# Will this change to a Trainium2 kernel pass its check?

The kernel runs 3 model parts in a row (wan, longf, mobilellm) on the 8 cores of one Trainium2 chip. It is written with Tile and Bass and kept as a source tree under src/, which a build step joins into one file. The check builds it, runs it in the instruction-level simulator with the race detector on, and compares the outputs with a reference. The source before the change passes.

## The change

~~~diff
--- a/src/schedule.py
+++ b/src/schedule.py
@@ -38,8 +38,6 @@
     consts.build(kit)
     begin(kit)
     norm.measure(kit)
-    norm.run(kit)
-    norm.rope_tables(kit)
     qkv.queries(kit)
     qkv.keys(kit)
     qkv.values(kit)
--- a/src/wan/norm.py
+++ b/src/wan/norm.py
@@ -45,51 +45,54 @@
             s.finish(dve, sb["x_half1"])
             s.finish(act, sb["ln_stat"], sb["eps6"])
             s.finish(s.pe, sb["heat"], kit.ps[1])
-def run(kit):
-    nc, sb = kit.nc, kit.sb
-    with section(kit, "wan norm turned") as s:
-        pe, dve, act = s.pe, s.dve, s.act
-        turned, emptied = {}, {}
-        def turn(b, k):
-            j = 12 * b + k
-            p = kit.bank16(j % 4)[:, 0:256]
-            if j >= 4:
-                pe.after(*emptied[j - 4])
-            for a in range(2):
-                last = nc.tensor.transpose(p[:, a * 128:(a + 1) * 128], tile(kit, 2 * b + a)[:, k * 128:(k + 1) * 128], sb["ident"][:])
-            turned[j] = pe.did(last)
-        def modulate(b, k):
-            j = 12 * b + k
-            p, out = kit.bank16(j % 4)[:, 0:256], sb[f"h_t{b}"][:, k, :]
-            scale, shift = sb["mod"][:, 12 + k:13 + k], sb["mod"][:, k:k + 1]
-            line = act if k % 5 in (0, 2) else dve
-            line.after(pe, turned[j])
-            if line is dve:
-                n = dve.did(nc.vector.tensor_scalar(out=out, in0=p, scalar1=scale, scalar2=shift, op0=ALU.mult, op1=ALU.add))
-            else:
-                n = act.did(nc.scalar.activation(out, p, ACT.Identity, scale=scale, bias=shift))
-            emptied[j] = (line, n)
-            if k >= C.KT - 4:
-                s.finish(line, sb[f"h_t{b}"])
+class Turned:
+    def __init__(self, kit, s):
+        self.kit, self.s, self.turned, self.emptied = kit, s, {}, {}
+    def begin(self):
+        kit, s = self.kit, self.s
         warm(kit, s, 4, 14)
         ready = mod.apply_first(kit, s, kit.bank(7)[:, 0:24])
-        act.after(dve, ready)
-        dve.after(dve, ready)
-        s.refill(dve, ready, "w_cq1")
-        for k in range(3):
-            turn(0, k)
-        for j in range(24):
-            modulate(j // 12, j % 12)
-            if j + 3 < 24:
-                turn((j + 3) // 12, (j + 3) % 12)
-        s.finish(pe, sb["x_half0"], sb["x_half1"], sb["ident"], sb["halves"], sb["mod_a_rows"], sb["heat"], kit.ps[2])
-        s.finish(dve, sb["mod"], sb["vecs"], kit.ps[0], kit.ps[1], kit.ps[3])
-        s.finish(act, kit.ps[1], kit.ps[0])
-def rope_tables(kit):
+        s.act.after(s.dve, ready)
+        s.dve.after(s.dve, ready)
+        s.refill(s.dve, ready, "w_cq1")
+    def psum(self, b, k):
+        return self.kit.bank16(4 * b + k % 4)[:, 0:256]
+    def turn(self, b, k):
+        kit, pe = self.kit, self.s.pe
+        if k >= 4:
+            pe.after(*self.emptied[b, k - 4])
+        for a in range(2):
+            last = kit.nc.tensor.transpose(self.psum(b, k)[:, a * 128:(a + 1) * 128], tile(kit, 2 * b + a)[:, k * 128:(k + 1) * 128], kit.sb["ident"][:])
+        self.turned[b, k] = pe.did(last)
+    def modulate(self, b, k):
+        nc, sb, line, p = self.kit.nc, self.kit.sb, self.s.act if k % 5 in (0, 2) else self.s.dve, self.psum(b, k)
+        scale, shift, out = sb["mod"][:, 12 + k:13 + k], sb["mod"][:, k:k + 1], sb[f"h_t{b}"][:, k, :]
+        line.after(self.s.pe, self.turned[b, k])
+        if line is self.s.dve:
+            n = line.did(nc.vector.tensor_scalar(out=out, in0=p, scalar1=scale, scalar2=shift, op0=ALU.mult, op1=ALU.add))
+        else:
+            n = line.did(nc.scalar.activation(out, p, ACT.Identity, scale=scale, bias=shift))
+        self.emptied[b, k] = (line, n)
+        self.s.touch(line, 4 * b + k % 4)
+    def run(self, b, ahead, step):
+        for k in range(C.KT + ahead):
+            if k < C.KT:
+                self.turn(b, k)
+                step()
+            if k >= ahead:
+                self.modulate(b, k - ahead)
+    def wait(self, b):
+        for line in (self.s.act, self.s.dve):
+            self.s.pe.after(line, max(n for (tiles, _), (by, n) in self.emptied.items() if tiles == b and by is line))
+    def finish(self):
+        s, sb = self.s, self.kit.sb
+        s.finish(s.pe, sb["x_half0"], sb["x_half1"], sb["ident"], sb["halves"], sb["mod_a_rows"], sb["heat"])
+        s.finish(s.dve, sb["mod"], sb["vecs"], sb["h_t0"], sb["h_t1"])
+        s.finish(s.act, sb["h_t0"], sb["h_t1"])
+def rope_tables(kit, s):
     nc, sb = kit.nc, kit.sb
-    with section(kit, "wan rotary tables") as s:
-        for a in range(2):
-            s.dve.did(nc.vector.tensor_copy(sb["cos2"][:, :, :, a], sb["cos"][:]))
-            s.dve.did(nc.vector.tensor_scalar(out=sb["sin2"][:, :, :, a], in0=sb["sin"][:], scalar1=-1.0 if a == 0 else 1.0, scalar2=None, op0=ALU.mult))
-        s.finish(s.dve, sb["cos"], sb["sin"], sb["cos2"], sb["sin2"])
+    for a in range(2):
+        s.dve.did(nc.vector.tensor_copy(sb["cos2"][:, :, :, a], sb["cos"][:]))
+        s.dve.did(nc.vector.tensor_scalar(out=sb["sin2"][:, :, :, a], in0=sb["sin"][:], scalar1=-1.0 if a == 0 else 1.0, scalar2=None, op0=ALU.mult))
+    s.finish(s.dve, sb["cos"], sb["sin"])
 
--- a/src/wan/qkv.py
+++ b/src/wan/qkv.py
@@ -2,14 +2,15 @@
 from src.common.exchange import gather, swap
 from src.common.lines import section
 from src.common.norms import rsqrt
-from src.wan import config as C, memkv, mod
+from src.wan import config as C, memkv, mod, norm
 from src.wan.bias import bias_row
 QUERIES, KEYS = 0, 1
-def project(kit, s, name, i, psum):
+def project(kit, s, name, i, psum, step=lambda k: None):
     w = [s.weights(f"w_{name}{j}") for j in range(2)] if i == 0 else [kit.stream.get(f"w_{name}{j}") for j in range(2)]
     if name != "v":
         bias_row(kit, psum, f"b_{name}")
     for k in range(C.KT):
+        step(k)
         h = kit.sb[f"h_t{i // 2}"][:, k, i % 2 * 128:i % 2 * 128 + 128]
         last = kit.nc.tensor.matmul(psum, lhsT=h, rhs=w[k // 6][:, k % 6, :], start=name == "v" and k == 0, stop=k == C.KT - 1)
     n = s.pe.did(last)
@@ -19,15 +20,16 @@
         if name != "v":
             s.refill(upto="w_cq1")
     return n
-def rotate(kit, s, which, i, psum, gain):
+def rotate(kit, s, which, i, psum, gain, n=None):
     nc, sb, dve, act = kit.nc, kit.sb, s.dve, s.act
     at = 4 * which + i
-    act.after(s.pe)
+    act.after(s.pe, n)
     act.after(act)
     act.did(nc.scalar.activation(sb["square"][:, 0:C.G], psum, ACT.Square, accum_out=sb["ssq"][:, at:at + 1]))
     dve.after(act)
     raw = sb["raw"][:, i % 2, :]
-    free = dve.did(nc.vector.tensor_tensor(out=raw, in0=psum, in1=sb[gain][:], op=ALU.mult))
+    dve.did(nc.vector.tensor_tensor(out=raw, in0=psum, in1=sb[gain][:], op=ALU.mult))
+    s.touch(dve, i)
     pairs = lambda x: x.rearrange("p (h f a) -> p h f a", h=3, a=2)
     cos = sb["cos2"][:, i, :, :].unsqueeze(1).to_broadcast([128, 3, 64, 2])
     dve.after(dve)
@@ -38,21 +40,40 @@
         dve.did(nc.vector.tensor_tensor(out=pairs(b)[:, :, :, x], in0=pairs(raw)[:, :, :, 1 - x], in1=sin, op=ALU.mult))
     dve.after(dve)
     dve.did(nc.vector.tensor_tensor(out=sb["rot"][:, which, i, :], in0=a, in1=b, op=ALU.add))
-    return free
 def rotated(kit, s, name, which, gain):
-    sb, free = kit.sb, {}
     for i in range(C.TILES):
-        p = kit.bank(2 * which + i % 2)[:, 0:C.G]
-        if i >= 2:
-            s.pe.after(s.dve, free[i - 2])
+        p = kit.bank(i)[:, 0:C.G]
         project(kit, s, name, i, p)
-        free[i] = rotate(kit, s, which, i, p, gain)
+        rotate(kit, s, which, i, p, gain)
+    rotated_all(kit, s, gain)
+def rotated_all(kit, s, gain):
+    sb = kit.sb
     s.finish(s.pe, sb["h_t0"], sb["h_t1"], sb["ones_sq"], sb["brow_g"])
     s.finish(s.act, sb["square"], sb["ssq"])
-    s.finish(s.dve, sb["raw"], sb["rope_a"], sb["rope_b"], sb["rot"], sb[gain], sb["cos2"], sb["sin2"], kit.ps[which])
+    s.finish(s.dve, sb["raw"], sb["rope_a"], sb["rope_b"], sb["rot"], sb[gain], sb["cos2"], sb["sin2"])
 def queries(kit):
     with section(kit, "wan queries") as s:
-        rotated(kit, s, "q", QUERIES, "g_q")
+        tiles, at, left = norm.Turned(kit, s), [kit.bank(i)[:, 0:C.G] for i in range(C.TILES)], iter(range(C.KT))
+        def turn(k):
+            if k % 2 == 0 and (j := next(left, None)) is not None:
+                tiles.turn(1, j)
+                tiles.modulate(1, j)
+        tiles.begin()
+        tiles.run(0, 3, lambda: None)
+        for _ in range(2):
+            turn(0)
+        tiles.wait(0)
+        project(kit, s, "q", 0, at[0], turn)
+        project(kit, s, "q", 1, at[1], turn)
+        norm.rope_tables(kit, s)
+        rotate(kit, s, QUERIES, 0, at[0], "g_q", s.pe.n - 1)
+        rotate(kit, s, QUERIES, 1, at[1], "g_q")
+        tiles.wait(1)
+        for i in range(2, C.TILES):
+            project(kit, s, "q", i, at[i])
+            rotate(kit, s, QUERIES, i, at[i], "g_q")
+        tiles.finish()
+        rotated_all(kit, s, "g_q")
 def keys(kit):
     nc, sb = kit.nc, kit.sb
     with gather(kit, [(sb["sum_rows"][:], sb["sum_row"][:]), mod.rows(kit, "mod_b")], "R p f -> S (R p) f"):
~~~

## Review

The change replaces the norm section's turning with a class that runs inside the queries section. It calls s.touch, s.finish, s.refill, did and after. What do these methods do, and is touch defined with a line and a bank index?

~~~text
$ cat -n src/common/lines.py | sed -n '1,80p'
1	from contextlib import contextmanager
2	class Line:
3	    def __init__(self, engine, sem):
4	        self.engine, self.sem, self.n = engine, sem, 0
5	    def did(self, inst, by=1):
6	        inst.then_inc(self.sem, by)
7	        self.n += by
8	        return self.n
9	    def after(self, line, n=None):
10	        self.engine.wait_ge(line.sem, line.n if n is None else n)
11	class Section:
12	    def __init__(self, kit):
13	        nc, sem = kit.nc, kit.sems
14	        self.kit, self.done, self.loaded, self.read, self.groups, self.touched, self.recent = kit, {}, {}, {}, {}, {}, []
15	        self.pe, self.dve, self.act = Line(nc.tensor, sem["pe"]), Line(nc.vector, sem["dve"]), Line(nc.scalar, sem["act"])
16	        self.pool, self.sp = Line(nc.gpsimd, sem["pool"]), Line(nc.sync, sem["sp"])
17	    def finish(self, line, *tensors, n=None):
18	        self.done.setdefault((line.sem, line.n if n is None else n), []).extend(t[:] for t in tensors)
19	    def claim(self, line, *tensors):
20	        line.engine.clobber_nop([line.engine.lower_ap(t[:]) for t in tensors])
21	    def touch(self, line, *banks):
22	        for bank in banks:
23	            self.touched[line.sem, bank // 2] = line.n
24	    def load(self, group, tensor, parts, engine=None, reads=()):
25	        engine = engine or self.kit.nc.sync
26	        sem = self.kit.sems[group]
27	        entry = self.groups.setdefault(group, [sem, 0, []])
28	        for dst, src in parts:
29	            engine.dma_start(out=dst, in_=src).then_inc(sem, 16)
30	            entry[1] += 16
31	        entry[2] += [tensor, *reads]
32	    def weights(self, name, line=None):
33	        stream = self.kit.stream
34	        slot = stream.slot(name)
35	        if slot in self.loaded:
36	            (line or self.pe).engine.wait_ge(stream.sems[slot], self.loaded[slot])
37	        return stream.get(name)
38	    def drop(self, name, line=None, n=None, hold=False):
39	        stream, line = self.kit.stream, line or self.pe
40	        self.read[stream.slot(name)] = (line, line.n if n is None else n)
41	        stream.release(name)
42	        if not hold:
43	            self.refill()
44	    def release(self, name):
45	        self.kit.stream.release(name)
46	    def refill(self, line=None, n=None, upto=None, pace=None):
47	        stream = self.kit.stream
48	        if line:
49	            self.sp.after(line, n)
50	        while (slot := stream.free(upto)) is not None:
51	            if slot in self.read:
52	                self.sp.after(*self.read[slot])
53	            if pace and len(self.recent) >= pace:
54	                self.sp.engine.wait_ge(*self.recent[-pace])
55	            self.loaded[slot] = stream.issue(self.loaded.get(slot, 0))
56	            self.recent.append((stream.sems[slot], self.loaded[slot]))
57	    def prefetch(self, count):
58	        stream = self.kit.stream
59	        for _ in range(count):
60	            slot = stream.free(None)
61	            self.loaded[slot] = stream.issue()
62	    def keep(self, *names, line=None):
63	        stream, line = self.kit.stream, line or self.pe
64	        for name in names:
65	            self.read[stream.slot(name)] = (line, line.n)
66	    def close(self):
67	        stream = self.kit.stream
68	        for slot, (line, n) in self.read.items():
69	            if slot not in self.loaded:
70	                self.finish(line, stream.slots[slot], n=n)
71	        for (sem, pair), n in self.touched.items():
72	            self.done.setdefault((sem, n), []).append(self.kit.ps[pair][:])
73	        for line in (self.pe, self.dve, self.act, self.pool, self.sp):
74	            if line.n:
75	                self.done.setdefault((line.sem, line.n), [])
76	        for sem, n, tensors in self.groups.values():
77	            self.done.setdefault((sem, n), []).extend(t[:] for t in tensors)
78	        for slot, n in self.loaded.items():
79	            self.done.setdefault((stream.sems[slot], n), []).append(stream.slots[slot][:])
80	@contextmanager
~~~

Lines 1-80 of src/common/lines.py answer yes: touch at line 21 records the line's count under the sem and bank // 2, and close at line 71 hands kit.ps[pair] over. How does section use done?

~~~text
$ cat -n src/common/lines.py | sed -n '80,85p'
80	@contextmanager
81	def section(kit, name):
82	    s = Section(kit)
83	    with kit.tc.tile_critical(name=name, done=s.done):
84	        yield s
85	        s.close()
~~~

Lines 80-85 of src/common/lines.py showed that section is tc.tile_critical with done. Where in src/wan/mod.py does apply_first write bank 7 and read it, and on which engine does its returned count run?

~~~text
$ cat -n src/wan/mod.py | sed -n '1,80p'
1	from src.common.base import ACT, ALU, BF
2	from src.common.exchange import gather
3	from src.common.lines import section
4	from src.wan import config as C
5	def load(kit, s):
6	    sb, ins, act = kit.sb, kit.ins, kit.nc.scalar
7	    s.load("load_a", sb["cond_row"], [(sb["cond_row"][:], ins["wan_cond"][:, :])], act)
8	    rows, blocks = sb["vec_rows"], lambda x: x.rearrange("(a b) -> a b", b=128)
9	    s.load("load_a", rows, [
10	        (rows[0:72, :], blocks(ins["wan_b_mod"][:])), (rows[72:89, :], blocks(ins["wan_b_up"][0:2176])),
11	        (rows[89:90, :], blocks(ins["wan_b_up"][2112:2240])), (rows[90:93, :], blocks(ins["wan_b_v"][:])),
12	    ], act)
13	def partial(kit, s, names, per, blocks, psum, last_of_all=True):
14	    views = [s.weights(n) for n in names]
15	    for b in blocks:
16	        for k in range(3):
17	            w = views[k // per][:, k % per, b * 128:b * 128 + 128]
18	            last = kit.nc.tensor.matmul(psum[:, b:b + 1], lhsT=w, rhs=kit.sb["cond"][:, k:k + 1], start=k == 0, stop=k == 2)
19	    s.pe.did(last)
20	    for n in names if last_of_all else ():
21	        s.drop(n, hold=True)
22	def rows_out(kit, s, cols, psum, rows, psum_out):
23	    nc, parts = kit.nc, rows.shape[1]
24	    s.dve.after(s.pe)
25	    s.dve.did(nc.vector.tensor_copy(cols, psum))
26	    s.pe.after(s.dve)
27	    for i in range(parts):
28	        last = nc.tensor.transpose(psum_out[:, 128 * i:128 * i + 128], cols[:, 12 * i:12 * i + 12], kit.sb["ident_f"][:])
29	    s.dve.after(s.pe, s.pe.did(last))
30	    s.dve.did(nc.vector.tensor_copy(rows, psum_out.rearrange("p (a f) -> p a f", a=parts)))
31	def add_up(kit, s, rows, psum):
32	    return s.pe.did(kit.nc.tensor.matmul(psum, lhsT=rows, rhs=kit.sb["halves"][:], start=True, stop=True))
33	def vectors(kit, s):
34	    nc, sb, (pe, dve, act) = kit.nc, kit.sb, (s.pe, s.dve, s.act)
35	    cond, vecs = kit.bank(7)[:, 0:3], kit.bank16(6)[:, 0:93]
36	    for k in range(3):
37	        last = nc.tensor.matmul(cond[:, k:k + 1], lhsT=sb["cond_row"][0:1, k * 128:k * 128 + 128], rhs=sb["ones_sq"][0:1, 0:1], start=True, stop=True)
38	    act.after(pe, pe.did(last))
39	    act.did(nc.scalar.activation(sb["cond"][:], cond, ACT.Silu))
40	    s.finish(act, kit.ps[3])
41	    pe.did(nc.tensor.transpose(vecs, sb["vec_rows"][:, :], sb["ident"][0:93, 0:93]))
42	    dve.after(pe)
43	    dve.did(nc.vector.tensor_copy(sb["vecs"][:], vecs))
44	    s.finish(dve, sb["vecs"], kit.ps[3])
45	    pe.after(act)
46	    s.finish(pe, sb["cond_row"], sb["vec_rows"], sb["ident"], sb["ones_sq"])
47	def first(kit, s):
48	    sb = kit.sb
49	    cols, rows = kit.bank(5)[:, 0:12], kit.bank(4)[0:12, 0:128]
50	    partial(kit, s, ["w_mod_a0", "w_mod_a1"], 2, range(12), cols)
51	    rows_out(kit, s, sb["mod_a"][:], cols, sb["mod_a_row"][:], rows)
52	    s.finish(s.dve, sb["mod_a"], sb["mod_a_row"], kit.ps[2])
53	    s.finish(s.pe, sb["cond"], sb["ident_f"])
54	def rows(kit, name):
55	    flat = lambda x: x[:].rearrange("p a f -> p (a f)")
56	    return flat(kit.sb[f"{name}_rows"]), flat(kit.sb[f"{name}_row"])
57	def spread_first(kit):
58	    return gather(kit, [rows(kit, "mod_a")], "R p f -> S (R p) f")
59	def apply_first(kit, s, psum):
60	    nc, sb = kit.nc, kit.sb
61	    add_up(kit, s, sb["mod_a_rows"][:, 0, :], psum)
62	    s.dve.after(s.pe)
63	    s.dve.did(nc.vector.tensor_tensor(out=sb["mod"][:, 0:24], in0=psum, in1=sb["vecs"][:, 0:24], op=ALU.add))
64	    s.dve.after(s.dve)
65	    return s.dve.did(nc.vector.tensor_scalar(out=sb["mod"][:, 12:24], in0=sb["mod"][:, 12:24], scalar1=1.0, scalar2=None, op0=ALU.add))
66	def second(kit, s, cols, half):
67	    partial(kit, s, ["w_mod_b0", "w_mod_b1", "w_mod_b2"], 1, range(12 * half, 12 * half + 12), cols, half == 1)
68	def second_out(kit, s, cols, psum):
69	    sb = kit.sb
70	    rows_out(kit, s, sb["mod_b"][:], cols, sb["mod_b_row"][:], psum)
71	    s.finish(s.dve, sb["mod_b"], sb["mod_b_row"], kit.ps[2], kit.ps[3])
72	    s.finish(s.pe, sb["cond"], sb["ident_f"])
73	def sums(kit, s):
74	    nc, sb, psum = kit.nc, kit.sb, kit.bank(6)[:, 0:48]
75	    for i in range(2):
76	        add_up(kit, s, sb["mod_b_rows"][:, i, :], psum[:, 24 * i:24 * i + 24])
77	    s.dve.after(s.pe)
78	    order = lambda x, names: x.rearrange(f"p ({names} b) -> p t i b", t=2, i=2)
79	    n = s.dve.did(nc.vector.tensor_tensor(
80	        out=order(sb["mod"][:, 24:72], "t i"), in0=order(psum, "i t"), in1=order(sb["vecs"][:, 24:72], "t i"), op=ALU.add))
~~~

Lines 59-65 of src/wan/mod.py showed apply_first: pe writes bank 7 by add_up, dve waits on pe and reads it, and ready is dve's later count. What do the rest of the queries and keys sections write, and in which banks?

~~~text
$ cat -n src/wan/qkv.py | sed -n '1,80p'
1	from src.common.base import ACT, ALU
2	from src.common.exchange import gather, swap
3	from src.common.lines import section
4	from src.common.norms import rsqrt
5	from src.wan import config as C, memkv, mod
6	from src.wan.bias import bias_row
7	QUERIES, KEYS = 0, 1
8	def project(kit, s, name, i, psum):
9	    w = [s.weights(f"w_{name}{j}") for j in range(2)] if i == 0 else [kit.stream.get(f"w_{name}{j}") for j in range(2)]
10	    if name != "v":
11	        bias_row(kit, psum, f"b_{name}")
12	    for k in range(C.KT):
13	        h = kit.sb[f"h_t{i // 2}"][:, k, i % 2 * 128:i % 2 * 128 + 128]
14	        last = kit.nc.tensor.matmul(psum, lhsT=h, rhs=w[k // 6][:, k % 6, :], start=name == "v" and k == 0, stop=k == C.KT - 1)
15	    n = s.pe.did(last)
16	    if i == C.TILES - 1:
17	        s.drop(f"w_{name}0", hold=True)
18	        s.drop(f"w_{name}1", hold=True)
19	        if name != "v":
20	            s.refill(upto="w_cq1")
21	    return n
22	def rotate(kit, s, which, i, psum, gain):
23	    nc, sb, dve, act = kit.nc, kit.sb, s.dve, s.act
24	    at = 4 * which + i
25	    act.after(s.pe)
26	    act.after(act)
27	    act.did(nc.scalar.activation(sb["square"][:, 0:C.G], psum, ACT.Square, accum_out=sb["ssq"][:, at:at + 1]))
28	    dve.after(act)
29	    raw = sb["raw"][:, i % 2, :]
30	    free = dve.did(nc.vector.tensor_tensor(out=raw, in0=psum, in1=sb[gain][:], op=ALU.mult))
31	    pairs = lambda x: x.rearrange("p (h f a) -> p h f a", h=3, a=2)
32	    cos = sb["cos2"][:, i, :, :].unsqueeze(1).to_broadcast([128, 3, 64, 2])
33	    dve.after(dve)
34	    a, b = sb["rope_a"][:, i % 2, :], sb["rope_b"][:, i % 2, :]
35	    dve.did(nc.vector.tensor_tensor(out=pairs(a), in0=pairs(raw), in1=cos, op=ALU.mult))
36	    for x in range(2):
37	        sin = sb["sin2"][:, i, :, x].unsqueeze(1).to_broadcast([128, 3, 64])
38	        dve.did(nc.vector.tensor_tensor(out=pairs(b)[:, :, :, x], in0=pairs(raw)[:, :, :, 1 - x], in1=sin, op=ALU.mult))
39	    dve.after(dve)
40	    dve.did(nc.vector.tensor_tensor(out=sb["rot"][:, which, i, :], in0=a, in1=b, op=ALU.add))
41	    return free
42	def rotated(kit, s, name, which, gain):
43	    sb, free = kit.sb, {}
44	    for i in range(C.TILES):
45	        p = kit.bank(2 * which + i % 2)[:, 0:C.G]
46	        if i >= 2:
47	            s.pe.after(s.dve, free[i - 2])
48	        project(kit, s, name, i, p)
49	        free[i] = rotate(kit, s, which, i, p, gain)
50	    s.finish(s.pe, sb["h_t0"], sb["h_t1"], sb["ones_sq"], sb["brow_g"])
51	    s.finish(s.act, sb["square"], sb["ssq"])
52	    s.finish(s.dve, sb["raw"], sb["rope_a"], sb["rope_b"], sb["rot"], sb[gain], sb["cos2"], sb["sin2"], kit.ps[which])
53	def queries(kit):
54	    with section(kit, "wan queries") as s:
55	        rotated(kit, s, "q", QUERIES, "g_q")
56	def keys(kit):
57	    nc, sb = kit.nc, kit.sb
58	    with gather(kit, [(sb["sum_rows"][:], sb["sum_row"][:]), mod.rows(kit, "mod_b")], "R p f -> S (R p) f"):
59	        with section(kit, "wan keys") as s:
60	            ready = memkv.turn_memory(kit, s)
61	            rotated(kit, s, "k", KEYS, "g_k")
62	            memkv.keys(kit, s, kit.bank(7)[:, 0:C.G], ready)
63	            mod.second(kit, s, kit.bank(5)[:, 0:24], 0)
64	            p = kit.bank(0)[0:9, 0:128]
65	            s.pe.after(s.act)
66	            s.dve.after(s.pe, s.pe.did(nc.tensor.transpose(p, sb["ssq"][:], sb["ident_f"][:])))
67	            s.dve.did(nc.vector.tensor_copy(sb["sum_row"][:], p))
68	            s.finish(s.dve, sb["sum_row"], kit.ps[0])
69	            mod.second(kit, s, kit.bank(5)[:, 0:24], 1)
70	            mod.second_out(kit, s, kit.bank(5)[:, 0:24], kit.bank(6)[0:12, 0:256])
71	            s.finish(s.pe, sb["ssq"], sb["ident_f"], sb["ident"])
72	def diagonal(kit, s, out, column):
73	    return s.dve.did(kit.nc.vector.tensor_scalar(out=out, in0=kit.sb["ident"][:], scalar1=column, scalar2=None, op0=ALU.mult))
74	def feature_major(kit, s, which, name, banks, ready, free=()):
75	    nc, sb, (pe, dve, act), out_of = kit.nc, kit.sb, (s.pe, s.dve, s.act), []
76	    for h in range(C.HEADS):
77	        p = kit.bank(banks[h])
78	        if h < len(free) and free[h]:
79	            pe.after(*free[h])
80	        for i in range(C.TILES):
~~~

Lines 42-71 of src/wan/qkv.py show that keys had banks 2 and 3 with a dve wait per reuse; the change gives banks 0 to 3 and drops it, while line 66 writes bank 0 (p of line 64) after a wait for act alone. Do memkv.turn_memory or memkv.keys use banks 0 to 3 or make pe wait for dve?

~~~text
$ cat -n src/wan/memkv.py | sed -n '1,49p'
1	from src.common.base import ACT, ALU
2	from src.common.exchange import gather
3	from src.wan import config as C
4	from src.wan.bias import bias_row
5	def project(kit, s, name, psum):
6	    bias_row(kit, psum, f"b_{name}")
7	    for i in range(2):
8	        w = s.weights(f"w_{name}{i}")
9	        for k in range(6):
10	            last = kit.nc.tensor.matmul(psum, lhsT=kit.sb["mem_t"][:, 6 * i + k, :], rhs=w[:, k, :], start=False, stop=i == 1 and k == 5)
11	        s.pe.did(last)
12	        s.drop(f"w_{name}{i}", hold=True)
13	def turn_memory(kit, s):
14	    nc, sb = kit.nc, kit.sb
15	    for q in range(3):
16	        p = kit.bank16(4 + q)
17	        for j in range(4):
18	            k = 4 * q + j
19	            last = nc.tensor.transpose(p[:, j * 128:(j + 1) * 128], sb["mem"][:, k * 128:(k + 1) * 128], sb["ident"][:])
20	        s.act.after(s.pe, s.pe.did(last))
21	        n = s.act.did(nc.scalar.activation(sb["mem_t"][:, 4 * q:4 * q + 4, :], p[:, 0:512].rearrange("p (a b) -> p a b", a=4), ACT.Copy))
22	    s.finish(s.pe, sb["mem"])
23	    s.finish(s.act, kit.ps[2], sb["mem_t"])
24	    return n
25	def keys(kit, s, psum, ready):
26	    nc, sb = kit.nc, kit.sb
27	    s.pe.after(s.act, ready)
28	    project(kit, s, "ck", psum)
29	    s.act.after(s.pe)
30	    s.act.after(s.act)
31	    n = s.act.did(nc.scalar.activation(sb["square"][:, 0:C.G], psum, ACT.Square, accum_out=sb["ssq"][:, 8:9]))
32	    s.finish(s.act, sb["square"], sb["ssq"], kit.ps[3])
33	    s.dve.after(s.act, n)
34	    s.dve.did(nc.vector.tensor_tensor(out=sb["mk"][:], in0=psum, in1=sb["g_ck"][:], op=ALU.mult))
35	    s.finish(s.dve, sb["mk"], sb["g_ck"], kit.ps[3])
36	def values(kit, s, psum):
37	    project(kit, s, "cv", psum)
38	    s.act.after(s.pe)
39	    return s.act.did(kit.nc.scalar.activation(kit.sb["memkv"][:, 3:6, :], psum.rearrange("p (a b) -> p a b", a=3), ACT.Copy))
40	def turn(kit, s, psum, diag):
41	    nc, sb = kit.nc, kit.sb
42	    for h in range(3):
43	        last = nc.tensor.matmul(psum[:, h * 128:(h + 1) * 128], lhsT=sb["mk"][:, h * 128:(h + 1) * 128], rhs=diag, start=True, stop=True)
44	    s.pe.did(last)
45	    s.act.after(s.pe)
46	    return s.act.did(nc.scalar.activation(sb["memkv"][:, 0:3, :], psum.rearrange("p (a b) -> p a b", a=3), ACT.Copy))
47	def share(kit):
48	    flat = lambda x, dims: x[:].rearrange(f"{dims} a f -> {dims} (a f)")
49	    return gather(kit, [(flat(kit.sb["memkv_all"], "p r"), flat(kit.sb["memkv"], "p"))], "R p f -> S p R f")
~~~

src/wan/memkv.py showed turn_memory in banks 4 to 6 with act reads, and keys in bank 7 with pe waiting for act, not for dve. Line 66's transpose into bank 0 may thus overtake dve's read in the first keys rotate. Does bias_row in src/wan/bias.py add a wait for dve or another bank?

~~~text
$ cat -n src/wan/bias.py | sed -n '1,24p'
1	GROUPED = {"b_q": (0, 0), "b_k": (0, 384), "b_ck": (32, 384), "b_cv": (64, 0)}
2	WIDE = ("b_o", "b_cq")
3	def load(kit, s):
4	    sb, ins = kit.sb, kit.ins
5	    s.load("load_k", sb["brow_g"], [(sb["brow_g"][row:row + 1, col:col + 384], ins[f"wan_{name}"][:].unsqueeze(0)) for name, (row, col) in GROUPED.items()])
6	def load_gains(kit, s):
7	    for name, src in (("g_q", "g_qn"), ("g_k", "g_kn"), ("g_ck", "g_ckn")):
8	        s.load("load_c", kit.sb[name], [(kit.sb[name][:], kit.ins[f"wan_{src}"][:].partition_broadcast(128))])
9	def load_late(kit, s, engine):
10	    sb, ins = kit.sb, kit.ins
11	    s.load("load_e", sb["brow"], [(sb["brow"][32 * i:32 * i + 1, :], ins[f"wan_{name}"][:].unsqueeze(0)) for i, name in enumerate(WIDE)], engine)
12	def load_gain(kit, s):
13	    for name, src in (("g_cq", "g_cqn"), ("b_co", "b_co")):
14	        s.load("load_i", kit.sb[name], [(kit.sb[name][:], kit.ins[f"wan_{src}"][:].partition_broadcast(128))])
15	def load_down(kit, s):
16	    s.load("load_f", kit.sb["b_down"], [(kit.sb["b_down"][:], kit.ins["wan_b_down"][:].partition_broadcast(128))])
17	def bias_row(kit, psum, name, lo=0, n=384):
18	    if name in GROUPED:
19	        row, col = GROUPED[name]
20	        rhs = kit.sb["brow_g"][row:row + 1, col + lo:col + lo + n]
21	    else:
22	        row = 32 * WIDE.index(name)
23	        rhs = kit.sb["brow"][row:row + 1, lo:lo + n]
24	    kit.nc.tensor.matmul(psum, lhsT=kit.sb["ones_sq"][row:row + 1, :], rhs=rhs, start=True, stop=False)
~~~

src/wan/bias.py lines 17-24 showed one tensor matmul with start=True and no wait in bias_row. How does the library detect races: by actual times or by an order of semaphores, and do accesses to PSUM count?

~~~text
$ grep -rnE '[Rr]ace' docs
(library or docs, not printed)
~~~

The docs grep pointed, in SKILL.md, to a page 02-tile on critical sections. Where do the docs treat the race detector of the simulator?

~~~text
$ grep -rnE 'race.?detect|detect_race|happens.?before|vector clock|RaceDetector|same.engine' docs
(library or docs, not printed)
~~~

The grep pointed to docs/trainium-docs/memories/02-psum.md, where line 206 says that the race detector reports a pair of accesses by two engines to one bank × quadrant that nothing orders, even on different bytes. What do the lines around 206 require as an order?

~~~text
$ cat -n docs/trainium-docs/memories/02-psum.md | sed -n '180,225p'
(library or docs, not printed)
~~~

Line 206 of docs/trainium-docs/memories/02-psum.md gives the rule to guard PSUM with semaphores by bank × quadrant, not by address. Where in docs/trainium-docs/programming-models/02-tile.md is the critical section with done described?

~~~text
$ grep -rnE 'tile_critical|done=' docs/trainium-docs/programming-models/02-tile.md
(library or docs, not printed)
~~~

The grep has hits at lines 118 and 160 of docs/trainium-docs/programming-models/02-tile.md; line 118 says that Tile adds no waits between the instructions of a section's body, and line 160 has Tile keep the drains if done= leaves out a tensor placed with alloc_sbuf_tensor_at. With done=, which order does Tile add, and which is left to the kernel?

~~~text
$ cat -n docs/trainium-docs/programming-models/02-tile.md | sed -n '133,176p'
(library or docs, not printed)
~~~

In docs/trainium-docs/programming-models/02-tile.md, line 153 says that with done= Tile holds a body instruction back until work ahead of it on the tensors that the instruction touches is over, and line 169 leaves the order of the body's own instructions to the kernel. So line 66 of src/wan/qkv.py gets no added wait against the keys body's own reads. How do bank and bank16 map banks 0 to 7 onto ps in the kit?

~~~text
$ cat -n src/common/base.py | sed -n '1,30p'
1	from concourse import bass, mybir
2	BF, F32, U8 = mybir.dt.bfloat16, mybir.dt.float32, mybir.dt.uint8
3	ALU, ACT, AX = mybir.AluOpType, mybir.ActivationFunctionType, mybir.AxisListType
4	PE, DVE, SCALAR, POOL, SP = (
5	    mybir.EngineType.PE, mybir.EngineType.DVE, mybir.EngineType.Activation, mybir.EngineType.Pool, mybir.EngineType.SP,
6	)
7	CORES = 8
8	GROUPS = [list(range(CORES))]
9	EXP_SET, RSQRT_SET = "natural_log_exp_and_others", "abs_reciprocal_sqrt_and_small"
10	HEADS_FROM = 2
11	SIZE = {BF: 2, F32: 4, U8: 1}
12	def nbytes(shape, dtype):
13	    n = SIZE[dtype]
14	    for d in shape[1:]:
15	        n *= d
16	    return n
17	class Kit:
18	    def __init__(self, tc, ins, outs):
19	        self.tc, self.nc, self.ins, self.outs = tc, tc.nc, ins, outs
20	        self.sb, self.stream, self.turn, self.collected = None, None, 0, 0
21	    def bank(self, b):
22	        return self.ps[b // 2][:, (b % 2) * 512:(b % 2) * 512 + 512]
23	    def pair(self, p):
24	        return self.ps[p][:, :]
25	    def bank16(self, b):
26	        return self.bank(b).bitcast(BF)
27	def head_group(pid):
28	    return (pid + 6 - HEADS_FROM) % 6
29	def ds(start, size):
30	    return bass.ds(start, size)
~~~

Lines 21 to 26 of src/common/base.py gave bank b as half b % 2 of ps[b // 2], so bank(0)[0:9, 0:128] of line 64 and bank(0)[:, 0:C.G] of the changed keys are both in bank 0 and share partitions 0 to 8. The keys body keeps no pe or act wait for dve's read in the first keys rotate ahead of the transpose in line 66. Does the changed kernel stop on bank 0?

## Verdict

1. The change runs the turning inside the queries section. It moves the keys from banks 2 and 3 to banks 0 to 3 and drops pe's wait for dve (src/wan/qkv.py line 47).
2. Queries: turn waits for emptied from k = 4 on, wait(0) precedes project's writes to bank 0, and rotate(0) waits for s.pe.n - 1, the last turn's count, later than project 0's. These accesses in queries are closed. The turning of b = 1 reaches bank 7 (k = 3) after wait(0), thus after apply_first's dve read. That pair is closed.
3. Keys, the weightiest: rotate(0) now lets dve read bank 0 into raw. Line 66 transposes ssq into bank(0)[0:9, 0:128] after s.pe.after(s.act) in line 65. Before, keys had no access to bank 0 ahead of that transpose.
4. Act's waits in keys (lines 25, 26; src/wan/memkv.py lines 20, 29, 30) are for pe and act; project, bias_row and mod.partial do not wait for dve. Nothing orders dve's read before pe's write, and Tile adds no waits between the instructions of a section's body. The detector likely reports the two engines' unordered accesses to bank 0: data race.

Forecast: data race.

## The check

~~~text
tile_stack_wan_longf_mobilellm.py: 49 modules, 2576 lines
E   concourse.bass_interp.WorkerRaceCondition: Worker process crashed during simulation: 1 (exit code 1), 2 (exit code 1), 3 (exit code 1), 4 (exit code 1), 5 (exit code 1), 6 (exit code 1), 7 (exit code 1), 8 (exit code 1)
E   Worker 1 raised bass_rust.PsumBankConflict: PSUM bank conflict (core 0): PE WRITE(ps0) and the earlier DVE READ(ps0) both use PSUM bank 0, partitions 0-31, and nothing orders them: the earlier instruction is DVE instruction #72 and engine PE is only synchronized with DVE instructions through #71. Two engines may not access one 2048-byte PSUM bank within the same 32-partition quadrant at the same time, reads included and whether or not their bytes overlap (here partitions 0-127 on DVE and 0-8 on PE): the bank is one single-ported RAM per partition and the hardware does not arbitrate. On trn2 the NEFF runs to completion and NRT reports TRAINIUM_NC_ERROR_TYPE_PSUM_COLLISION (NRT_EXEC_COMPLETED_WITH_ERR, code 1004), a colliding read can return corrupted data and a colliding Activation or DVE write is mostly dropped; measured for every pairing of a PE write, an Activation read or write and a DVE read or write in one block, clean across quadrants and across banks. Order the two with a semaphore wait, or put them on different banks. (neuron-cc's scheduler fences such pairs, in a pass co
E   Prior Instruction I-855 : DVE TensorTensor wait:S[DMAHOSTGEN0_88]>=16 out=[dt.bfloat16@timed_kernel/raw_267_set:[[768, 128], [1, 384]]] in=[dt.float32@ps0_set:[[1024, 128], [1, 384]], dt.bfloat16@timed_kernel/g_k_232_set:[[384, 128], [1, 384]]] op=AluOpType.mult  update:S[dve]++1 layer=timed_kernel
E   Current Instruction I-990 :  PE Matmult wait:S[act]>=31 out=[dt.float32@ps0_set:[[1024, 9], [1, 128]]] in=[dt.float32@timed_kernel/ident_f_140_set:[[128, 128], [1, 128]], dt.float32@timed_kernel/ssq_297_set:[[9, 128], [1, 9]]] start_tensor_calc=True stop_tensor_calc=True is_transpose=True tile_size=(128, 32) tile_position=(0, 0)  update:S[pe]++1 layer=timed_kernel
E   Prior READ AP: PhysicalAccessPattern(ap=[[1024, 128], [1, 384]], offset=0, dtype=dt.float32, dynamic_ap_info=None, memref='ps0', memsetref='ps0_set', shape_register=None, bass_ap=None)
E   Current WRITE AP: PhysicalAccessPattern(ap=[[1024, 9], [1, 128]], offset=0, dtype=dt.float32, dynamic_ap_info=None, memref='ps0', memsetref='ps0_set', shape_register=None, bass_ap=None)
E   Prior Instruction Traceback:
E     File "test_sim_stack_wan_longf_mobilellm.py", line 1161, in test_tile_stack_wan_longf_mobilellm
E       _rtest()
E     File "test_sim_stack_wan_longf_mobilellm.py", line 867, in test_tile_stack_wan_longf_mobilellm
E       _ret = tile_stack_wan_longf_mobilellm_kernel(tc, ins, outs)
E     File "src/main.py:7, in tile_stack_wan_longf_mobilellm_kernel
E       schedule__run(tc, ins, outs)
E     File "src/schedule.py:103, in schedule__run
E       schedule__wan_layer(kit, y0)
E     File "src/schedule.py:42, in schedule__wan_layer
E       wan_qkv__keys(kit)
E     File "src/wan/qkv.py:82, in wan_qkv__keys
E       wan_qkv__rotated(kit, s, "k", wan_qkv__KEYS, "g_k")
E     File "src/wan/qkv.py:47, in wan_qkv__rotated
E       wan_qkv__rotate(kit, s, which, i, p, gain)
E     File "src/wan/qkv.py:31, in wan_qkv__rotate
E       dve.did(nc.vector.tensor_tensor(out=raw, in0=psum, in1=sb[gain][:], op=common_base__ALU.mult))
E   Current Instruction Traceback:
E     File "test_sim_stack_wan_longf_mobilellm.py", line 1161, in test_tile_stack_wan_longf_mobilellm
E       _rtest()
E     File "test_sim_stack_wan_longf_mobilellm.py", line 867, in test_tile_stack_wan_longf_mobilellm
E       _ret = tile_stack_wan_longf_mobilellm_kernel(tc, ins, outs)
E     File "src/main.py:7, in tile_stack_wan_longf_mobilellm_kernel
E       schedule__run(tc, ins, outs)
E     File "src/schedule.py:103, in schedule__run
E       schedule__wan_layer(kit, y0)
E     File "src/schedule.py:42, in schedule__wan_layer
E       wan_qkv__keys(kit)
E     File "src/wan/qkv.py:87, in wan_qkv__keys
E       s.dve.after(s.pe, s.pe.did(nc.tensor.transpose(p, sb["ssq"][:], sb["ident_f"][:])))
E   (The other workers' errors are in this exception's `raised`, and on stderr.)
1 failed
~~~

## Finding the cause

The check printed PsumBankConflict on PSUM bank 0: dve instruction #72, the raw multiply at src/wan/qkv.py line 31, against pe's transpose at line 87, with pe synchronized through #71. Which banks does keys take in lines 76 to 148 of the changed file, so that another bank or a wait can be weighed?

~~~text
$ cat -n src/wan/qkv.py | sed -n '76,148p'
76	        rotated_all(kit, s, "g_q")
77	def keys(kit):
78	    nc, sb = kit.nc, kit.sb
79	    with gather(kit, [(sb["sum_rows"][:], sb["sum_row"][:]), mod.rows(kit, "mod_b")], "R p f -> S (R p) f"):
80	        with section(kit, "wan keys") as s:
81	            ready = memkv.turn_memory(kit, s)
82	            rotated(kit, s, "k", KEYS, "g_k")
83	            memkv.keys(kit, s, kit.bank(7)[:, 0:C.G], ready)
84	            mod.second(kit, s, kit.bank(5)[:, 0:24], 0)
85	            p = kit.bank(0)[0:9, 0:128]
86	            s.pe.after(s.act)
87	            s.dve.after(s.pe, s.pe.did(nc.tensor.transpose(p, sb["ssq"][:], sb["ident_f"][:])))
88	            s.dve.did(nc.vector.tensor_copy(sb["sum_row"][:], p))
89	            s.finish(s.dve, sb["sum_row"], kit.ps[0])
90	            mod.second(kit, s, kit.bank(5)[:, 0:24], 1)
91	            mod.second_out(kit, s, kit.bank(5)[:, 0:24], kit.bank(6)[0:12, 0:256])
92	            s.finish(s.pe, sb["ssq"], sb["ident_f"], sb["ident"])
93	def diagonal(kit, s, out, column):
94	    return s.dve.did(kit.nc.vector.tensor_scalar(out=out, in0=kit.sb["ident"][:], scalar1=column, scalar2=None, op0=ALU.mult))
95	def feature_major(kit, s, which, name, banks, ready, free=()):
96	    nc, sb, (pe, dve, act), out_of = kit.nc, kit.sb, (s.pe, s.dve, s.act), []
97	    for h in range(C.HEADS):
98	        p = kit.bank(banks[h])
99	        if h < len(free) and free[h]:
100	            pe.after(*free[h])
101	        for i in range(C.TILES):
102	            if h == 0:
103	                pe.after(dve, ready[i])
104	            last = nc.tensor.matmul(p[:, i * 128:(i + 1) * 128], lhsT=sb["rot"][:, which, i, h * 128:(h + 1) * 128], rhs=sb["diag8"][:, 4 * which + i, :], start=True, stop=True)
105	        line = dve if h == 1 else act
106	        line.after(pe, pe.did(last))
107	        out = sb[f"{name}{h}"]
108	        n = line.did(nc.scalar.activation(out[:], p, ACT.Copy) if line is act else nc.vector.tensor_copy(out[:], p))
109	        s.touch(line, banks[h])
110	        s.finish(line, out)
111	        out_of.append((line, n))
112	    return out_of
113	def values(kit):
114	    nc, sb = kit.nc, kit.sb
115	    with swap(kit, [*((sb[f"k_oth{h}"][:], sb[f"k_own{h}"][:]) for h in range(C.HEADS)), (sb["v_oth"][:], sb["v_own"][:])]):
116	        with section(kit, "wan values") as s:
117	            pe, dve, act, free = s.pe, s.dve, s.act, {}
118	            s.claim(dve, sb["diag8"], sb["diag_m"], sb["k_own1"], sb["q_t1"])
119	            s.claim(act, sb["rstd"], sb["v_own"], *(sb[f"{x}{h}"] for x in ("k_own", "q_t") for h in (0, 2)))
120	            def tile(i):
121	                p = kit.bank(4 + i % 2)[:, 0:C.G]
122	                if i >= 2:
123	                    pe.after(act, free[i - 2])
124	                act.after(pe, project(kit, s, "v", i, p))
125	                free[i] = act.did(nc.scalar.activation(sb["v_own"][:, i, :], p, ACT.Copy))
126	                s.touch(act, 4 + i % 2)
127	            for i in range(3):
128	                tile(i)
129	            psum = kit.bank(7)[:, 0:9]
130	            act.after(pe, pe.did(nc.tensor.matmul(psum, lhsT=sb["sum_rows"][:], rhs=sb["pick"][:], start=True, stop=True)))
131	            dve.after(act, rsqrt(s, sb["rstd"][:], psum, "eps6", 1.0 / C.D))
132	            ready = [diagonal(kit, s, sb["diag8"][:, 4 + i, :], sb["rstd"][:, 4 + i:5 + i]) for i in range(C.TILES)]
133	            tile(3)
134	            s.finish(act, sb["v_own"])
135	            left = feature_major(kit, s, KEYS, "k_own", (0, 1, 2), ready)
136	            dve.did(nc.vector.tensor_scalar(out=sb["rstd"][:, 0:4], in0=sb["rstd"][:, 0:4], scalar1=C.SCALE, scalar2=None, op0=ALU.mult))
137	            dve.after(dve)
138	            ready = [diagonal(kit, s, sb["diag8"][:, i, :], sb["rstd"][:, i:i + 1]) for i in range(C.TILES)]
139	            last = diagonal(kit, s, sb["diag_m"][:], sb["rstd"][:, 8:9])
140	            memkv.values(kit, s, kit.bank(6)[:, 0:C.G])
141	            s.touch(act, 6)
142	            feature_major(kit, s, QUERIES, "q_t", (3, 0, 1), ready, (None, *left[:2]))
143	            pe.after(dve, last)
144	            memkv.turn(kit, s, kit.bank(7)[:, 0:C.G], sb["diag_m"][:])
145	            s.touch(act, 7)
146	            s.finish(act, sb["memkv"], sb["eps6"])
147	            s.finish(dve, sb["diag8"], sb["diag_m"], sb["rstd"])
148	            s.finish(pe, sb["h_t0"], sb["h_t1"], sb["ones_sq"], sb["brow_g"], sb["mem_t"], sb["rot"], sb["sum_rows"], sb["pick"], sb["ident"], sb["mk"], *kit.ps)
~~~

Lines 77 to 92 show the keys section: bank 7 for memkv.keys, bank 5 for mod.second, banks 5 and 6 for second_out, and bank 0 for p. By the diff the projects take banks 0 to 3; by src/wan/memkv.py turn_memory takes banks 4 to 6, and bank 4 is read by act alone in this section. Does the kernel pass when p takes bank 4, whose act read line 86 already covers?

The message names PSUM bank 0: dve instruction #72, the raw multiply of rotate (src/wan/qkv.py line 31), reads it, pe's transpose of ssq (line 87) writes it, and pe is synchronized with dve only through #71. The change set rotated to bank(i), so the first keys tile now lies in bank 0; before, rotated in keys took banks 2 and 3, and nothing in keys used bank 0 ahead of the transpose. It also dropped the pe wait for dve in rotated. Line 86 waits for act, and act's Square comes before dve's read and never waits for it, so nothing orders the pair. Bank 4 has one earlier use in this section, the first block of memkv.turn_memory, which act reads; line 86 waits for act, so the transpose there is ordered without a new wait.

~~~diff
--- a/src/wan/qkv.py
+++ b/src/wan/qkv.py
@@ -82,11 +82,11 @@
             rotated(kit, s, "k", KEYS, "g_k")
             memkv.keys(kit, s, kit.bank(7)[:, 0:C.G], ready)
             mod.second(kit, s, kit.bank(5)[:, 0:24], 0)
-            p = kit.bank(0)[0:9, 0:128]
+            p = kit.bank(4)[0:9, 0:128]
             s.pe.after(s.act)
             s.dve.after(s.pe, s.pe.did(nc.tensor.transpose(p, sb["ssq"][:], sb["ident_f"][:])))
             s.dve.did(nc.vector.tensor_copy(sb["sum_row"][:], p))
-            s.finish(s.dve, sb["sum_row"], kit.ps[0])
+            s.finish(s.dve, sb["sum_row"], kit.ps[2])
             mod.second(kit, s, kit.bank(5)[:, 0:24], 1)
             mod.second_out(kit, s, kit.bank(5)[:, 0:24], kit.bank(6)[0:12, 0:256])
             s.finish(s.pe, sb["ssq"], sb["ident_f"], sb["ident"])
~~~

The kernel likely passes: the transpose into bank 4 follows act's last count, dve's copy follows the transpose, and ps[2] is listed for dve at the copy and again in second_out. Banks 0 to 3 keep their listing through touch in rotate. The queries section ran ahead of the reported conflict, so its order likely holds.

~~~text
tile_stack_wan_longf_mobilellm.py: 49 modules, 2576 lines
Relative error of output 0 in the simulator: 2.555e-03
Relative error of output 1 in the simulator: 5.157e-03
Relative error of output 2 in the simulator: 6.198e-03
1 passed
~~~

The fix was run again with one part left out at a time (lines of the changed kernel):
- src/wan/qkv.py:85: needed; without it: E   concourse.bass_interp.WorkerRaceCondition: Worker process crashed during simulation: 1 (exit code 1), 2 (exit code 1), 3 (exit code 1), 4 (exit code 1), 5 (exit code 1), 6 (exit code 1), 7 (exit c
- src/wan/qkv.py:89: not needed, the check passes without it.

What is left of the fix, which passes:

~~~diff
--- a/src/wan/qkv.py
+++ b/src/wan/qkv.py
@@ -82,7 +82,7 @@
             rotated(kit, s, "k", KEYS, "g_k")
             memkv.keys(kit, s, kit.bank(7)[:, 0:C.G], ready)
             mod.second(kit, s, kit.bank(5)[:, 0:24], 0)
-            p = kit.bank(0)[0:9, 0:128]
+            p = kit.bank(4)[0:9, 0:128]
             s.pe.after(s.act)
             s.dve.after(s.pe, s.pe.did(nc.tensor.transpose(p, sb["ssq"][:], sb["ident_f"][:])))
             s.dve.did(nc.vector.tensor_copy(sb["sum_row"][:], p))
~~~

## Why

The change moved the tiles of rotated in src/wan/qkv.py to bank(i), so in the keys section dve's raw multiply of the first tile reads PSUM bank 0. The later transpose of ssq still wrote bank 0 after s.pe.after(s.act), and act's Square does not wait for that dve read. The check raised PsumBankConflict for this pair: dve instruction #72, with pe synchronized only through #71. Moving p to bank 4 passed; leaving out that line brought a WorkerRaceCondition back, while the edit to s.finish was not needed. The change also dropped pe's wait on free[i - 2]; the runs do not isolate its part.

In these runs, the transpose of ssq behind a wait for act held where its bank had no earlier reader in the keys section or act alone as that reader, and failed where dve had read it and pe had no wait for that read.

Read before the verdict: src/common/lines.py:1-80, src/common/lines.py:80-85, src/wan/mod.py:1-80, src/wan/qkv.py:1-80, src/wan/memkv.py:1-49, src/wan/bias.py:1-24, docs/trainium-docs/memories/02-psum.md:180-225, docs/trainium-docs/programming-models/02-tile.md:133-176, src/common/base.py:1-30.
